# Will this change to a Trainium2 kernel pass its check?

The kernel runs 3 model parts in a row (gemma, jetmoe, whisper) on the 8 cores of one Trainium2 chip. It is written with Tile and Bass and kept as a source tree under src/, which a build step joins into one file. The check builds it, runs it in the instruction-level simulator with the race detector on, and compares the outputs with a reference. The source before the change passes.

## The change

~~~diff
--- a/src/outputs.py
+++ b/src/outputs.py
@@ -1,14 +1,9 @@
 from src.common.arena import BF16
-from src.gemma.config import BLOCKS, D, PARTS, WIDTH
+from src.gemma.config import BLOCKS, D, PARTS
 class Landing:
     def __init__(self, k, name):
         self.k = k
         self.rows = k.nc.dram_tensor(name, [512, D], BF16)
-    def clear(self, zero):
-        wide = zero[:].unsqueeze(1).broadcast_to([128, BLOCKS, WIDTH])
-        for i in range(4):
-            at = self.rows[i * 128 : (i + 1) * 128, :].rearrange("p (b n) -> p b n", b=BLOCKS)
-            self.k.nc.sync.dma_start(out=at, in_=wide)
     def place_of(self, rank):
         return self.rows[:, :].rearrange("(i r a) (b n) -> r b a i n", r=8, a=16, b=BLOCKS)[rank]
     def collect(self, exchange, mine):
@@ -18,5 +13,6 @@
             k.nc.sync.dma_start(out=own[b], in_=mine[b * 16 : b * 16 + 16])
         exchange.to_first(self.place_of, mine[0:PARTS], self.rows[:, :])
     def store(self, out):
-        self.k.nc.sync.dma_start(out=out[:, :], in_=self.rows[:, 0 : out.shape[1]])
+        k = self.k
+        k.nc.gpsimd.dma_start(out=out[:, :], in_=self.rows[:, 0 : out.shape[1]], cond=k.pool_id == 0)
 
--- a/src/plan.py
+++ b/src/plan.py
@@ -1,6 +1,6 @@
 from src.common.arena import KB, SBUF_BYTES
 CONSTS = (
-    ("c_ramp", 1024), ("c_row", 32), ("c_table", 32), ("c_zero", 768), ("c_ident", 256), ("c_ident32", 512), ("c_fold", 480), ("c_fold0", 480), ("c_fold1", 480),
+    ("c_ramp", 1024), ("c_row", 32), ("c_table", 32), ("c_ident", 256), ("c_ident32", 512), ("c_fold", 480), ("c_fold0", 480), ("c_fold1", 480),
     ("c_same", 512), ("vec_cols", 256), ("w_rows", 256), ("w_cols", 384), ("w_bv", 640), ("w_bias", 2304),
 )
 ROWS = (
--- a/src/schedule.py
+++ b/src/schedule.py
@@ -4,7 +4,6 @@
 from src.common.kernel import ACT, Kernel
 from src.common.order import Event, Timeline
 from src.common.pipeline import Semaphores
-from src.gemma.config import WIDTH
 from src.gemma.layer import Gemma
 from src.jetmoe.gates import Slots
 from src.jetmoe.layer import JetMoe
@@ -31,13 +30,10 @@
         slots = Slots(k)
         whisper.load_vectors()
         landing = [Landing(k, f"y{n}") for n in range(2)]
-        zero = k.place("c_zero", [128, WIDTH], BF16)
-        k.nc.vector.memset(zero[:], 0.0)
         rounds = k.exchange
         def main():
             gemma.prepare()
             yield from gemma.attend(rounds.open([*gemma.recv[0:4], gemma.hT], 8), whisper.memory.turn)
-            k.line.spawn(cleared(), rank=4, delay=40000)
             k.line.spawn(slots.make(k), rank=4)
             moe.slots = slots
             whisper.prepare()
@@ -61,10 +57,6 @@
             round3 = rounds.open([*moe.recv, whisper.h_all[0], landing[0].rows], 6)
             landing[0].collect(round3, gemma.rows.y0)
             return round3
-        def cleared():
-            for one in landing:
-                one.clear(zero)
-                yield 0, 15000
         def collect():
             k.nc.gpsimd.tensor_copy(k.place("c_table", [128, 1], BF16)[0:1, :], whisper.h_all[1][0:1, 0:1])
             landing[1].collect(rounds.current, moe.y1)
~~~

## Review

The change drops the clearing of the two landing buffers, removes the c_zero tile from the constants and moves the output store to the gpsimd queue with a condition on pool_id. This read asks how src/outputs.py places, collects and stores rows before the change.

~~~text
$ cat -n src/outputs.py | sed -n '1,40p'
1	from src.common.arena import BF16
2	from src.gemma.config import BLOCKS, D, PARTS, WIDTH
3	class Landing:
4	    def __init__(self, k, name):
5	        self.k = k
6	        self.rows = k.nc.dram_tensor(name, [512, D], BF16)
7	    def clear(self, zero):
8	        wide = zero[:].unsqueeze(1).broadcast_to([128, BLOCKS, WIDTH])
9	        for i in range(4):
10	            at = self.rows[i * 128 : (i + 1) * 128, :].rearrange("p (b n) -> p b n", b=BLOCKS)
11	            self.k.nc.sync.dma_start(out=at, in_=wide)
12	    def place_of(self, rank):
13	        return self.rows[:, :].rearrange("(i r a) (b n) -> r b a i n", r=8, a=16, b=BLOCKS)[rank]
14	    def collect(self, exchange, mine):
15	        k = self.k
16	        own = self.place_of(0)
17	        for b in range(BLOCKS):
18	            k.nc.sync.dma_start(out=own[b], in_=mine[b * 16 : b * 16 + 16])
19	        exchange.to_first(self.place_of, mine[0:PARTS], self.rows[:, :])
20	    def store(self, out):
21	        self.k.nc.sync.dma_start(out=out[:, :], in_=self.rows[:, 0 : out.shape[1]])
~~~

Lines 15 to 21 of src/outputs.py show collect writing the core's own rows at place_of(0), calling exchange.to_first, and store reading self.rows through nc.sync. This read asks where src/schedule.py opens the last rounds and calls store, and what runs between.

~~~text
$ cat -n src/schedule.py | sed -n '1,80p'
1	from contextlib import ExitStack
2	from concourse import mybir
3	from src.common.arena import BF16
4	from src.common.kernel import ACT, Kernel
5	from src.common.order import Event, Timeline
6	from src.common.pipeline import Semaphores
7	from src.gemma.config import WIDTH
8	from src.gemma.layer import Gemma
9	from src.jetmoe.gates import Slots
10	from src.jetmoe.layer import JetMoe
11	from src.outputs import Landing
12	from src.plan import sbuf_map
13	from src.whisper.layer import SENDS, Whisper
14	E = mybir.EngineType
15	def run(tc, ins, outs):
16	    with ExitStack() as stack:
17	        k = Kernel(tc, stack, sbuf_map(), ins, outs)
18	        k.line = Timeline()
19	        k.gates = Semaphores(tc, "gate", 2)
20	        gemma, whisper = Gemma(k), Whisper(k)
21	        gemma.load_vectors()
22	        gemma.load()
23	        whisper.memory.load_frames()
24	        gemma.load_ffn()
25	        whisper.memory.load_weights()
26	        moe = JetMoe(k, gemma)
27	        moe.load()
28	        whisper.load()
29	        k.stream.go_on()
30	        gemma.rows.load()
31	        slots = Slots(k)
32	        whisper.load_vectors()
33	        landing = [Landing(k, f"y{n}") for n in range(2)]
34	        zero = k.place("c_zero", [128, WIDTH], BF16)
35	        k.nc.vector.memset(zero[:], 0.0)
36	        rounds = k.exchange
37	        def main():
38	            gemma.prepare()
39	            yield from gemma.attend(rounds.open([*gemma.recv[0:4], gemma.hT], 8), whisper.memory.turn)
40	            k.line.spawn(cleared(), rank=4, delay=40000)
41	            k.line.spawn(slots.make(k), rank=4)
42	            moe.slots = slots
43	            whisper.prepare()
44	            yield from gemma.inner()
45	            second = rounds.open([*gemma.recv[4:8], moe.h_all], 8)
46	            k.line.spawn(moe.share(), rank=4)
47	            yield from gemma.outer(second, moe.take_over(second), moe.hush)
48	            k.keep_warm(5)
49	            yield from whisper.memory.keys(gemma.cols[:, 54:57])
50	            yield from whisper.memory.values()
51	            yield from moe.main(third_round)
52	            k.preload(ACT.Sqrt)
53	            yield moe.finished[0]
54	            yield from whisper.main(rounds.current, moe.y1[0:64, 0, :], last_round, opened, collect)
55	        opened = Event()
56	        def last_round():
57	            yield moe.finished[3]
58	            rounds.open([*whisper.buffers, landing[1].rows], SENDS + 1)
59	            k.line.fire(opened, 0)
60	        def third_round():
61	            round3 = rounds.open([*moe.recv, whisper.h_all[0], landing[0].rows], 6)
62	            landing[0].collect(round3, gemma.rows.y0)
63	            return round3
64	        def cleared():
65	            for one in landing:
66	                one.clear(zero)
67	                yield 0, 15000
68	        def collect():
69	            k.nc.gpsimd.tensor_copy(k.place("c_table", [128, 1], BF16)[0:1, :], whisper.h_all[1][0:1, 0:1])
70	            landing[1].collect(rounds.current, moe.y1)
71	            for one, out in zip(landing, outs):
72	                one.store(out)
73	        k.line.spawn(main(), rank=5)
74	        with tc.manual_schedule(engines={E.PE, E.Pool, E.Activation, E.DVE}):
75	            k.line.run()
76	            rounds.close()
77	        print(f"PE timeline: {k.line.now / 1e3:.0f} us, waiting {k.line.stalls / 1e3:.0f} us")
~~~

This search asks where to_first, pool_id, cond= and c_zero appear over the whole of src/.

~~~text
$ grep -rnE 'to_first|pool_id|cond=|c_zero' src
src/outputs.py:19:        exchange.to_first(self.place_of, mine[0:PARTS], self.rows[:, :])
src/schedule.py:34:        zero = k.place("c_zero", [128, WIDTH], BF16)
src/common/rows.py:6:    mine = source.rearrange("(i r a) d -> r a i d", r=8, a=ROWS)[k.ds(k.pool_id, 1)]
src/common/exchange.py:21:    def to_first(self, place_of, mine, whole):
src/common/kernel.py:20:        self.pool_id = tc.nc.gpsimd.partition_id()
src/plan.py:3:    ("c_ramp", 1024), ("c_row", 32), ("c_table", 32), ("c_zero", 768), ("c_ident", 256), ("c_ident32", 512), ("c_fold", 480), ("c_fold0", 480), ("c_fold1", 480),
~~~

Lines 56 to 72 of src/schedule.py show each landing tensor listed in a round, then collect storing both after landing[1].collect; pool_id is set at src/common/kernel.py line 20 and cond= appears nowhere in src/. This read asks how exchange.py sends, counts and waits.

~~~text
$ cat -n src/common/exchange.py | sed -n '1,80p'
1	from concourse import mybir
2	from concourse.replica_groups import get_cc_xor_peer_info
3	Pool = mybir.EngineType.Pool
4	ALL = [list(range(8))]
5	SCATTER = "R (S a) d -> S (R a) d"
6	GATHER = "R p f -> S p R f"
7	GATHER_ROWS = "R (b a) n -> S (R a) (b n)"
8	class Round:
9	    def __init__(self, tc, cc):
10	        self.tc, self.cc, self.free = tc, cc, list(cc.sems)
11	    def _send(self, out, in_, **pattern):
12	        sem = self.free.pop(0)
13	        n = self.cc.remote_dma_broadcast_einops(out, in_, remote_sem=sem, **pattern)
14	        return lambda: self.cc.wait_inc(sem, n, acquire=[out])
15	    def scatter(self, recv, send):
16	        return self._send(recv, send, rearrange=SCATTER, sizes={"S": 8})
17	    def gather(self, every, mine):
18	        return self._send(every, mine, repeat=GATHER)
19	    def gather_rows(self, every, mine, blocks):
20	        return self._send(every, mine, repeat=GATHER_ROWS, sizes={"b": blocks})
21	    def to_first(self, place_of, mine, whole):
22	        sem = self.free.pop(0)
23	        for arm in self.tc.SwitchCoreId([Pool]):
24	            rank = arm.logical % 8
25	            peers = {r: get_cc_xor_peer_info(arm.logical, rank ^ r, node_id_4=arm.node_id_4) for r in range(8) if r != rank}
26	            if rank:
27	                to = peers[0]
28	                self.cc.remote_dma(
29	                    place_of(rank), mine, remote_sem=sem, pid=to.peer_pid, routing_id=to.peer_routing_id, dma_engine_mask=to.peer_dma_mask)
30	            else:
31	                self.cc.wait_entry_barrier(synchronizes=[whole])
32	                self.cc.wait_inc(sem, sum(p.peer_dma_mask.bit_count() for p in peers.values()), acquire=[whole])
33	class Exchange:
34	    def __init__(self, tc):
35	        self.tc, self.context = tc, None
36	    def open(self, outs, sends):
37	        self.close()
38	        self.context = self.tc.collective(replica_groups=ALL, shared_outs=[t[:, :] if len(t.shape) == 2 else t[:] for t in outs], sems=sends)
39	        self.current = Round(self.tc, self.context.__enter__())
40	        return self.current
41	    def close(self):
42	        if self.context:
43	            assert not self.current.free, f"{len(self.current.free)} sends of the round are missing"
44	            self.context.__exit__(None, None, None)
45	            self.context = None
~~~

Lines 21 to 32 of exchange.py show rank 0 calling wait_entry_barrier and wait_inc for the whole tensor, and the other ranks sending. Open hazards: what cond does to the semaphores, unwritten rows or outputs off rank 0, bytes shifted by c_zero, Pool queue order. Where do docs/ explain cond?

~~~text
$ grep -rnE '\bcond\b' docs
(library or docs, not printed)
~~~

The search in docs/ pointed to docs/SKILL.md line 58 and to docs/trainium-docs/engines/05-dma-engines.md lines 197 and 516, all about DMAs skipped at run time. This read asks what the skip rule around line 197 says about increments and earlier DMAs still in flight.

~~~text
$ cat -n docs/trainium-docs/engines/05-dma-engines.md | sed -n '165,225p'
(library or docs, not printed)
~~~

Lines 172 and 197 to 200 of 05-dma-engines.md say a skipped gpsimd DMA still raises its semaphore at once, and that Tile's own self-wait keeps it safe on assigned semaphores. The question is where lib/concourse accepts cond and what types it demands.

~~~text
$ grep -rnE '\bcond\b( =|:|=| is|\.)' lib/concourse
(library or docs, not printed)
~~~

The search in lib/ pointed to bass_primitives_rust.pyi line 408, among others, with cond as a scalar value. Beside cond, the bytes shifted by c_zero are open: this read asks how plan.py turns CONSTS into offsets, so whether removing 768 bytes moves other regions.

~~~text
$ cat -n src/plan.py | sed -n '1,48p'
1	from src.common.arena import KB, SBUF_BYTES
2	CONSTS = (
3	    ("c_ramp", 1024), ("c_row", 32), ("c_table", 32), ("c_zero", 768), ("c_ident", 256), ("c_ident32", 512), ("c_fold", 480), ("c_fold0", 480), ("c_fold1", 480),
4	    ("c_same", 512), ("vec_cols", 256), ("w_rows", 256), ("w_cols", 384), ("w_bv", 640), ("w_bias", 2304),
5	)
6	ROWS = (
7	    ("g_own", 3072), ("g_x1", 6144), ("g_y0", 3072), ("g_gain", 1536), ("g_row", 256), ("g_h", 1536), ("g_shard", 1152), ("row_junk", 768), ("row_sum", 1536),
8	    ("g_stat", 32),
9	)
10	SLOTS = (("m_small", 512), ("m_pick", 1280), ("m_scaled", 1280), ("m_back", 1024), ("m_hsT0", 1024), ("m_hsT1", 1024))
11	ATTENTION = (
12	    ("g_qT", 2048), ("g_kT", 2048), ("g_v", 2048), ("g_mixT", 2048), ("cosT", 2048), ("sinT", 2048), ("cos_in", 1024), ("sin_in", 1024),
13	    ("g_rot", 4096), ("g_th", 3072), ("g_p", 3072), ("g_pT", 1536), ("g_cs", 1024), ("g_soft", 128),
14	)
15	FFN = (("g_hid", 9216), ("g_gelu", 4096), ("gap", 8320), ("m_tri", 512), ("m_hs", 832), ("m_silu", 1408))
16	EXPERT = (("m_hgT", 5120), ("m_hidT", 7040), ("m_y", 8192), ("m_act", 1280), ("w_x", 4608))
17	OVERFLOW = (("o_act", 512), ("o_hid", 256), ("o_pos", 32))
18	WHISPER = (
19	    ("w_hT", 1920), ("w_qT", 576), ("w_kT", 576), ("w_v", 640), ("w_sc", 1920), ("w_p", 4608), ("w_pT", 2304), ("w_mix", 640),
20	    ("w_mixT", 576), ("w_part", 2560), ("w_hid", 960), ("w_small", 512), ("w_st", 64), ("w_tail", 192), ("w_mask", 384),
21	)
22	TRAFFIC = (("w_h", 2 * 3072), ("w_recv", 3 * 2560), ("w_every", 512))
23	def stack(spans, base, items):
24	    for name, size in items:
25	        spans[name] = (base, size)
26	        base += (size + 31) // 32 * 32
27	    return base
28	def sbuf_map():
29	    s = {}
30	    at = 0
31	    for items in (CONSTS, ROWS, SLOTS, (("w_ckT", 4608), ("w_cv", 3840), ("send", 9216), ("recv", 18432))):
32	        at = stack(s, at, items)
33	    regions = (
34	        ((("g_hT", 18432),), (("m_h_all", 18432),), (("m_recv", 16384),), TRAFFIC),
35	        (ATTENTION, FFN, EXPERT, WHISPER, (("c_tmp", 1024), ("c_tmp2", 32))),
36	    )
37	    for region in regions:
38	        at = max(stack(s, at, items) for items in region)
39	    s["c_mask"] = (s["m_hsT0"][0], 1536)
40	    s["vec_rows"] = (s["send"][0], 256)
41	    s["w_h0"] = (s["g_x1"][0], 3072)
42	    stack(s, s["w_x"][0], OVERFLOW)
43	    stack(s, stack(s, s["send"][0], (("m_send", 16384),)), (("o_w", 8192), ("o_pick", 3072)))
44	    stack(s, s["m_y"][0], (("o_down", 4096), ("o_hgT", 4096)))
45	    s["m_hT"], s["m_yT"] = (s["m_y"][0], 8192), (s["m_hgT"][0], 5120)
46	    s["g_junk"] = (s["send"][0] + 4608, 4608)
47	    s["ring"] = (at, (SBUF_BYTES - at) // 64 * 64)
48	    return s
~~~

Lines 23 to 47 of plan.py stack the spans of each group, with the groups of one region starting at the same base, and the ring takes the remaining bytes in multiples of 64, so every span after c_table moves 768 bytes lower and the ring grows. Coverage of rows is open: this read asks what BLOCKS, WIDTH, D and PARTS are in src/gemma/config.py.

~~~text
$ cat -n src/gemma/config.py | sed -n '1,19p'
1	D = 2304
2	KT = D // 128
3	TOK = 512
4	TT = TOK // 128
5	HEAD = 256
6	HIDDEN = 1152
7	FT = HIDDEN // 128
8	EPS = 1e-6
9	BLOCKS, WIDTH = 6, 384
10	PARTS = BLOCKS * 16
11	SPEC = {
12	    "gemma_w_q": (None, ("core_a", "core_b", "hbm")),
13	    "gemma_w_k": (None, ("core_a", "core_b")),
14	    "gemma_w_v": (None, ("core_a", "core_b")),
15	    "gemma_w_o": (("core_a", "core_b", "hbm"), None),
16	    "gemma_w_gate": (None, ("core_a", "core_b", "hbm")),
17	    "gemma_w_up": (None, ("core_a", "core_b", "hbm")),
18	    "gemma_w_down": (("core_a", "core_b", "hbm"), None),
19	}
~~~

config.py lines 9 and 10 give 6 blocks, width 384, PARTS 96, so place_of over 8 ranks spans all rows and columns. This search asks where lib/ holds wait_inc, acquire and the entry barrier on shared outputs.

~~~text
$ grep -rnE 'cond=[^ ]*(\(| )?[a-z_]* ?== ?|def (wait_entry_barrier|wait_inc|_exit_barrier|__exit__)|acquire: |shared_outs:' lib/concourse
(library or docs, not printed)
~~~

lib/concourse/tile.py lines 727 and 1200 hold wait_inc and the barrier. The earlier search pointed to bass_primitives_rust.pyi line 408, for cond on DMA calls. This read asks what dma_start demands of cond.

~~~text
$ cat -n lib/concourse/bass_primitives_rust.pyi | sed -n '384,432p'
(library or docs, not printed)
~~~

dma_start accepts a scalar value as cond. One wait that guards the store on rank 0 is wait_inc with acquire. This read asks what lib/concourse/tile.py line 727 onwards orders for the buffers that acquire names.

~~~text
$ cat -n lib/concourse/tile.py | sed -n '727,785p'
(library or docs, not printed)
~~~

By tile.py lines 739 to 741, when a core names in acquire= a buffer that its peers wrote, its own subsequent accesses to that buffer are held until the announced data has arrived. Open: how the check treats unwritten outputs off rank 0. Does the changed kernel pass?

## Verdict

1. The change removes both clears and c_zero, and moves the two stores from sync to gpsimd under pool_id == 0.
2. Unwritten rows: config.py lines 9 and 10 (6 blocks, width 384, 96 parts) and place_of over 8 ranks cover 512 by 2304 on rank 0, from collect's own writes and seven sends. Elsewhere the clears filled the gaps; now the read is skipped there.
3. Order: wait_inc with acquire (exchange.py line 32) makes the later store wait for the arrivals, on either queue.
4. Pool blocking: on rank 0 the store now likely holds Pool until the arrivals, but to_first precedes it in the trace on each rank, and the peers' to_first sends need nothing issued after rank 0's store. A cycle is unlikely.
5. Skip: 05-dma-engines.md lines 197 to 200 say a skip still increments, and on the semaphores that Tile assigns, its self-wait keeps the skip rule. dma_start accepts a scalar value as cond.
6. Memory: plan.py stacks the spans, so those after c_table move down 768 bytes together, and the ring grows.
7. Heaviest risk, still open: outputs unwritten on seven ranks. Formerly they held zeros and their own rows, so a comparison there would likely have failed already; weighed as harmless.

Forecast: passes.

## The check

~~~text
tile_stack_gemma_jetmoe_whisper.py: 36 modules, 1664 lines
Relative error of output 0 in the simulator: 6.394e-03
Relative error of output 1 in the simulator: 7.468e-03
Relative error of output 2 in the simulator: 9.043e-03
1 passed
~~~

## What the pass rests on

The run passed with errors of 6.394e-03, 7.468e-03 and 9.043e-03 on outputs 0, 1 and 2. Outputs 0 and 1 are no longer stored off rank 0, and that did not fail the check. The clears are gone, so the condition is what keeps other ranks from reading rows. What happens when the store runs on each rank?

The condition pool_id == 0 on the store in src/outputs.py keeps ranks 1 to 7 from reading rows. On those ranks collect writes just place_of(0), that is 16 of each 128 rows, and exchange.py lines 26 to 29 send to rank 0 alone, so the rest of the tensor is unwritten now that the clears are gone. Without the condition, these ranks should copy unwritten DRAM, and the simulator should likely refuse that as an uninitialized read.

~~~diff
--- a/src/outputs.py
+++ b/src/outputs.py
@@ -14,5 +14,5 @@
         exchange.to_first(self.place_of, mine[0:PARTS], self.rows[:, :])
     def store(self, out):
         k = self.k
-        k.nc.gpsimd.dma_start(out=out[:, :], in_=self.rows[:, 0 : out.shape[1]], cond=k.pool_id == 0)
+        k.nc.gpsimd.dma_start(out=out[:, :], in_=self.rows[:, 0 : out.shape[1]])
 
~~~

Bad read: the build likely succeeds, then workers of ranks other than 0 (worker 2 to worker 8) likely stop in the run at the store in src/outputs.py with a message on uninitialized bytes of y0 or y1.

~~~text
tile_stack_gemma_jetmoe_whisper.py: 36 modules, 1664 lines
E   concourse.bass_interp.WorkerFailure: Worker process crashed during simulation: 2 (exit code 1), 3 (exit code 1), 4 (exit code 1), 5 (exit code 1), 6 (exit code 1), 7 (exit code 1), 8 (exit code 1)
E   Worker 2 raised bass_rust.NonfiniteError: y0 has 1032192 nan elements, 87.5%
E   caused by RuntimeError: in instruction I-7928: OpDebugInfo(OpDebugInfoData { op_name: None, tensorizer_id: None, filename: Some("tile_stack_gemma_jetmoe_whisper.py"), lineno: Some(1151), bass_funcname: Some("outputs__Landing.store"), kernel_name: Some("test_tile_stack_gemma_jetmoe_whisper:timed_kernel"), 
E   (The other workers' errors are in this exception's `raised`, and on stderr.)
1 failed
~~~

## Why

In src/outputs.py, Landing.store now issues on the gpsimd queue with cond=k.pool_id == 0, so ranks 1 to 7 skip reading their landing rows, seven eighths of which only the removed clears had filled. On rank 0, collect's own writes and the seven sends of to_first cover the rows. With the condition alone removed, workers 2 to 8 crashed; worker 2's NonfiniteError at Landing.store names 1032192 NaN elements of y0, 87.5%: the share that collect leaves unwritten there. The other workers' messages are not among the lines shown. The runs do not isolate the move to gpsimd, the wait for arrivals on rank 0 or the shifted memory map.

In this kernel, the check passed where ranks 1 to 7 either cleared their landing rows or skipped the read, and failed with neither.

Read before the verdict: src/outputs.py:1-40, src/schedule.py:1-80, src/common/exchange.py:1-80, docs/trainium-docs/engines/05-dma-engines.md:165-225, src/plan.py:1-48, src/gemma/config.py:1-19, lib/concourse/bass_primitives_rust.pyi:384-432, lib/concourse/tile.py:727-785.
